# Will this change to a Trainium2 kernel pass its check?

The kernel runs 3 model parts in a row (nomic, lumina, bloom560) on the 8 cores of one Trainium2 chip. It is written with Tile and Bass and kept as a source tree under src/, which a build step joins into one file. The check builds it, runs it in the instruction-level simulator with the race detector on, and compares the outputs with a reference. The source before the change passes.

## The change

~~~diff
--- a/src/bloom/first.py
+++ b/src/bloom/first.py
@@ -5,7 +5,7 @@
 from src.lumina.mod import mod
 def gate_up(k):
     nc, pe, act, dve = k.nc, k.pe, k.act, k.dve
-    x = k.at("l_h2")[:, 0, :].rearrange("p (b j) -> p b j", b=LKB)
+    x = k.at("l_h2_0")[:, 0, :].rearrange("p (b j) -> p b j", b=LKB)
     ps = [k.bank(i)[:, 0:64].rearrange("p (f t) -> p f t", f=FB) for i in range(2)]
     pe.wait(k.free[0], k.free[1])
     for out, w in zip(ps, (k.t["l_gate"], k.t["l_up"])):
--- a/src/common/exchange.py
+++ b/src/common/exchange.py
@@ -1,10 +1,15 @@
 from contextlib import ExitStack
-ALL = [list(range(8))]
-GATHER, ROWS, SCATTER = ("R p c -> S p R c", "repeat"), ("R p c -> S (R p) c", "repeat"), ("R p s f -> s p R f", "rearrange")
+from concourse.libnrt import PhysicalAddress, get_dma_mask_from_physical, logical_to_physical_core_id
+from concourse.mybir import EngineType
+CORES = 8
+ALL = [list(range(CORES))]
+GATHER, SCATTER = ("R p c -> S p R c", "repeat"), ("R p s f -> s p R f", "rearrange")
+FIRST = ("to core 0", None)
 GROUPS = (
-    {"mod": ("l_mod", GATHER), "n_mix": ("n_recv", SCATTER), "z": ("l_zs", GATHER), "y0": ("y0_rows", ROWS)},
-    {"l_mix": ("l_recv", SCATTER), "x16": ("b_x16s", GATHER), "h2": ("l_h2", GATHER), "b_part0": ("b_px", GATHER), "b_mix": ("b_every", GATHER)},
-    {"b_parts": ("b_parts", GATHER), **{f"rs{c}": (f"l_sum{c}", SCATTER) for c in range(3)}, **{f"y1_{c}": (f"y1_rows{c}", ROWS) for c in range(3)}},
+    {"mod": ("l_mod", GATHER), "n_mix": ("n_recv", SCATTER), "z": ("l_zs", GATHER), "y0": ("y0_rows", FIRST)},
+    {"l_mix": ("l_recv", SCATTER), "x16": ("b_x16s", GATHER), **{f"h2_{q}": (f"l_h2_{q}", GATHER) for q in range(4)},
+     "b_part0": ("b_px", GATHER), "b_mix": ("b_every", GATHER)},
+    {"b_parts": ("b_parts", GATHER), **{f"rs{c}": (f"l_sum{c}", SCATTER) for c in range(3)}, **{f"y1_{c}": (f"y1_rows{c}", FIRST) for c in range(3)}},
 )
 class Exchange:
     def __init__(self, k, dram):
@@ -17,9 +22,31 @@
         self.cc = self.stack.enter_context(self.k.tc.collective(replica_groups=ALL, shared_outs=list(self.outs.values()), sems=len(self.outs)))
     def send(self, name, src):
         pattern, form = self.transfers[name][1]
-        out, sem = self.outs[name], self.cc.sems[list(self.transfers).index(name)]
+        out, sem = self._out_and_sem(name)
         inc = self.cc.remote_dma_broadcast_einops(out, src, remote_sem=sem, **{form: pattern})
         self.cc.wait_inc(sem, inc, acquire=[out])
+    def send_to_first(self, name, src):
+        out, sem = self._out_and_sem(name)
+        n = src.shape[0]
+        for arm in self.k.tc.SwitchCoreId([EngineType.Pool]):
+            rank = arm.logical % CORES
+            if rank == 0:
+                self.cc.wait_inc(sem, sum(_mask(arm, r).bit_count() for r in range(1, CORES)), acquire=[out])
+            else:
+                to = _address(arm, 0)
+                self.cc.remote_dma(out[n * rank : n * rank + n, :], src, remote_sem=sem, pid=to.pnc, routing_id=to.rid, dma_engine_mask=_mask(arm, rank))
+    def _out_and_sem(self, name):
+        return self.outs[name], self.cc.sems[list(self.transfers).index(name)]
     def close(self):
         self.stack.close()
+def _physical(arm, rank):
+    return logical_to_physical_core_id(arm.logical - arm.logical % CORES + rank, int(arm) // 128)
+def _address(arm, rank):
+    return PhysicalAddress.from_phys(_physical(arm, rank))
+def _mask(arm, rank):
+    return get_dma_mask_from_physical(_physical(arm, rank), _physical(arm, 0))
+def on_first(k, engine):
+    for arm in k.tc.SwitchCoreId([engine]):
+        if arm.logical % CORES == 0:
+            yield
 
--- a/src/common/plan.py
+++ b/src/common/plan.py
@@ -20,8 +20,8 @@
     second = lumina.work(heads["qT"].at, end(heads))
     low = bloom.persist(end(second))
     third = bloom.work(end(low))
-    h = pack(ring[f"ring{KEPT.stop}"].at, ("l_recv", (128, 8, 192), BF), ("l_h2", (128, 8, 1536), BF))
-    parts = pack(h["l_h2"].at, *((f"l_sum{c}", (128, 8, 512), BF) for c in range(3)))
+    h = pack(ring[f"ring{KEPT.stop}"].at, ("l_recv", (128, 8, 192), BF), *((f"l_h2_{q}", (128, 8, 384), BF) for q in range(4)))
+    parts = pack(h["l_h2_0"].at, *((f"l_sum{c}", (128, 8, 512), BF) for c in range(3)))
     assert end(first) <= ring["ring0"].at and end(third) <= ring[f"ring{KEPT.start}"].at and end(parts) <= SLAB
     out = [const, kept, recv1, recv2, heads, first, second, low, third, ring, h, parts]
     assert sum(map(len, out)) == len(set().union(*out)), "two buffers of one name"
--- a/src/lumina/ffn.py
+++ b/src/lumina/ffn.py
@@ -6,24 +6,24 @@
     k.t["l_units"] = units
     k.t["l_gate"], k.t["l_up"] = (lambda b, f, n=n: units[n][b // 4][:, b % 4, f * 128 : f * 128 + 128] for n in ("gate", "up"))
     k.t["l_down"] = lambda b, o: units["down"][o // 4][:, b, o % 4 * 128 : o % 4 * 128 + 128]
-def tokens(k, b, a):
-    return k.at("l_h2")[:].rearrange("p r (b j) -> p r b j", b=KB)[:, 4 * a : 4 * a + 4, b, :]
 def hidden(k, steps, side):
     nc, pe, act, dve = k.nc, k.pe, k.act, k.dve
-    for f, a in steps:
-        i = a
+    for q, f in steps:
+        i = f % 2
         banks, done = (4 + i, 6 + i), []
+        x = k.at(f"l_h2_{q}")[:].rearrange("p r (b j) -> p b r j", b=KB)
         for bank, w in zip(banks, (k.t["l_gate"], k.t["l_up"])):
+            ps = k.bank(bank)[:, 0:256]
             pe.wait(k.free[bank])
             for b in range(KB):
-                inst = nc.tensor.matmul(k.bank(bank), w(b, f), tokens(k, b, a), start=b == 0, stop=b == KB - 1)
+                inst = nc.tensor.matmul(ps, w(b, f), x[:, b], start=b == 0, stop=b == KB - 1)
             done.append(pe.tick(inst))
             if bank == banks[0]:
-                t = act.do([done[0], k.t.get(f"l_tanh{i}")], nc.scalar.activation, k.at(f"l_tanh{i}")[:], k.bank(bank), TANH, scale=0.5)
-                s = k.free[bank] = k.t[f"l_tanh{i}"] = dve.do([t], nc.vector.scalar_tensor_tensor, k.at(f"l_silu{i}")[:], k.at(f"l_tanh{i}")[:], 1.0, k.bank(bank), ADD, MUL)
+                t = act.do([done[0], k.t.get(f"l_tanh{i}")], nc.scalar.activation, k.at(f"l_tanh{i}")[:], ps, TANH, scale=0.5)
+                s = k.free[bank] = k.t[f"l_tanh{i}"] = dve.do([t], nc.vector.scalar_tensor_tensor, k.at(f"l_silu{i}")[:], k.at(f"l_tanh{i}")[:], 1.0, ps, ADD, MUL)
             next(side, None)
-        cols = slice(512 * a, 512 * a + 512)
-        k.free[banks[1]] = k.t["l_hid"] = dve.do([s, done[1]], nc.vector.scalar_tensor_tensor, k.at("l_hid")[:, f, cols], k.at(f"l_silu{i}")[:], 0.5, k.bank(banks[1]), MUL, MUL)
+        cols = slice(256 * q, 256 * q + 256)
+        k.free[banks[1]] = k.t["l_hid"] = dve.do([s, done[1]], nc.vector.scalar_tensor_tensor, k.at("l_hid")[:, f, cols], k.at(f"l_silu{i}")[:], 0.5, ps, MUL, MUL)
 def down(k, c, side):
     nc, pe, act, dve = k.nc, k.pe, k.act, k.dve
     part = k.at(f"l_part{c % 2}")
@@ -36,8 +36,8 @@
                 inst = nc.tensor.matmul(k.bank(bank), k.t["l_down"](b, 4 * c + i), k.at("l_hid")[:, b, 512 * a : 512 * a + 512], start=b == 0, stop=b == FB - 1)
             done = pe.tick(inst)
             lane, copy = (act, nc.scalar.copy) if a else (dve, nc.vector.tensor_copy)
-            dst = part[:, 4 * a : 4 * a + 4, i, :]
-            k.free[bank] = lane.do([done], copy, dst, k.bank(bank).rearrange("p (r j) -> p r j", r=4))
+            dst = part[:, :, i, 64 * a : 64 * a + 64].rearrange("p r (q j) -> p q r j", q=2)
+            k.free[bank] = lane.do([done], copy, dst, k.bank(bank).rearrange("p (q r j) -> p q r j", q=2, r=8))
             next(side, None)
     k.stream.release(k.t["l_units"]["down"][c], done)
 def rows(k, c):
--- a/src/lumina/oproj.py
+++ b/src/lumina/oproj.py
@@ -4,6 +4,8 @@
 from src.common.norm import Norm
 from src.lumina.config import EPS, KB, OWN
 from src.lumina.mod import mod
+def quarters(ap):
+    return ap.rearrange("p (q j) -> p q j", q=4)
 def transpose_mix(k):
     nc, pe = k.nc, k.pe
     flat = k.at("l_recv")[:].rearrange("p r e -> p (r e)")
@@ -22,7 +24,8 @@
     nc, pe, act, dve = k.nc, k.pe, k.act, k.dve
     keys(k, range(8), 2)
     transpose_mix(k)
-    x, xT, xb, mT = k.at("l_res"), k.at("l_xT"), k.at("l_xb"), k.at("l_mT")
+    x, xT, mT = k.at("l_res"), k.at("l_xT"), k.at("l_mT")
+    xb = k.at("l_xb")[:].rearrange("p q b j -> p b q j")
     w, gate = Weights(k, "l_o", 3, 4, 512), mod(k, 2)
     norm = Norm(k, x, k.at("l_c"), k.at("l_sq"), k.at("l_ln")[:], k.at("l_r")[:], KB, OWN, 3, EPS, (6, 7))
     pe.wait(*k.t["l_mT"].values())
@@ -35,10 +38,10 @@
         if o % 4 == 3:
             w.release(done)
         if o:
-            norm.add(o - 1, xb[:, o - 1, :], cast)
+            norm.add(o - 1, xb[:, o - 1], cast)
         ready = k.free[b] = dve.do([done], nc.vector.scalar_tensor_tensor, x[:, o, :], k.bank(b)[:, 0:OWN], gate[:, o : o + 1], xT[:, o % 6, :], MUL, ADD)
-        cast = act.do([ready], nc.scalar.copy, xb[:, o, :], x[:, o, :])
-    norm.add(KB - 1, xb[:, KB - 1, :], cast)
+        cast = act.do([ready], nc.scalar.copy, xb[:, o], quarters(x[:, o, :]))
+    norm.add(KB - 1, xb[:, KB - 1], cast)
     norm.center(ready)
     k.act.do([], nc.scalar.copy, k.at("b_x16")[:], x[:, 0:8, 0:16])
     dve.wait(norm.rstd())
@@ -48,5 +51,5 @@
     for b in range(KB):
         scaled = dve.tick(nc.vector.scalar_tensor_tensor(c[:, b, :], c[:, b, :], scale[:, b : b + 1], norm.r, MUL, MUL))
         act.wait(scaled)
-        k.t["l_xb"][b] = act.tick(nc.scalar.activation(xb[:, b, :], c[:, b, :], IDENT, bias=shift[:, b : b + 1]))
+        k.t["l_xb"][b] = act.tick(nc.scalar.activation(xb[:, b], quarters(c[:, b, :]), IDENT, bias=shift[:, b : b + 1]))
 
--- a/src/lumina/plan.py
+++ b/src/lumina/plan.py
@@ -19,10 +19,10 @@
     )
     attn = pack(at, ("l_pT0", (128, KT, 512), BF), ("l_pT1", (128, KT, 512), BF), ("b_keys", (128, 16, 2, 4, 64), BF))
     tail = pack(
-        heads, ("l_res", (128, KB, OWN), F32), ("l_xb", (128, KB, OWN), BF), ("l_c", (128, KB, OWN), F32),
-        *((f"l_{n}{i}", (128, 512), F32) for i in range(2) for n in ("tanh", "silu")), ("l_hid", (128, 4, 1024), BF),
+        heads, ("l_res", (128, KB, OWN), F32), ("l_xb", (128, 4, KB, 32), BF), ("l_c", (128, KB, OWN), F32),
+        *((f"l_{n}{i}", (128, 256), F32) for i in range(2) for n in ("tanh", "silu")), ("l_hid", (128, 4, 1024), BF),
     )
-    over = pack(tail["l_tanh0"].at, ("l_mT", (128, KB, OWN), BF), ("l_sq", (128, KB, OWN), BF))
+    over = pack(tail["l_hid"].at, ("l_mT", (128, KB, OWN), BF), ("l_sq", (128, KB, OWN), BF))
     assert tail["l_hid"].end <= attn["b_keys"].at and tail["l_res"].end <= at
     down = pack(attn["b_keys"].at, *((f"l_part{i}", (128, 8, 4, 128), BF) for i in range(2)))
     last = pack(tail["l_c"].at, ("l_yT", (128, KB, OWN), BF), *((f"l_rows{c}", (128, 512), BF) for c in range(CHUNKS)))
--- a/src/nomic/inputs.py
+++ b/src/nomic/inputs.py
@@ -24,9 +24,9 @@
         k.t["n_own"] = sem.tick(nc.sync.dma_start(own[64:80, i, :], x[bass.ds(pid * 16 + 128 * i, 16), :]))
 def load_tables(k):
     nc, sem = k.nc, Load(k.tc, "n_tab")
-    h = nc.scalar.partition_id() // 4
+    h = nc.gpsimd.partition_id() // 4
     cos, sin = k.at("n_cos"), k.at("n_sin")
     for i, hh in enumerate((h, 1 - h)):
-        load_rows(nc.scalar, sem, cos[:, 5 * i : 5 * i + 5, :], k.ins["nomic_cos"], hh, [(0, 4), (4, 5)])
-        k.t["n_tab"] = load_rows(nc.scalar, sem, sin[:, 5 * i : 5 * i + 5, 1, :], k.ins["nomic_sin"], hh, [(0, 4), (4, 5)])
+        load_rows(nc.gpsimd, sem, cos[:, 5 * i : 5 * i + 5, :], k.ins["nomic_cos"], hh, [(0, 4), (4, 5)])
+        k.t["n_tab"] = load_rows(nc.gpsimd, sem, sin[:, 5 * i : 5 * i + 5, 1, :], k.ins["nomic_sin"], hh, [(0, 4), (4, 5)])
 
--- a/src/schedule.py
+++ b/src/schedule.py
@@ -1,10 +1,11 @@
+from concourse.mybir import EngineType
 from src.bloom import attend as b_attend
 from src.bloom import cache, final, first, setup
 from src.bloom import ffn as b_ffn
 from src.common import consts, heads
 from src.common.arena import SLAB
 from src.common.core import Core
-from src.common.exchange import Exchange
+from src.common.exchange import Exchange, on_first
 from src.common.names import BF
 from src.common.plan import loads, whole
 from src.common.section import section
@@ -17,11 +18,11 @@
 from src.nomic import attend, ffn, inputs, oproj, output, qkv
 def nomic(k, ex):
     with section(k, "nomic_qkv"):
+        k.stream.feed(2, k.act)
         inputs.load_x(k)
-        k.stream.feed(2, k.act)
-        inputs.load_tables(k)
         k.nc.scalar.preload_act_table_set(k.EXP_LN)
         consts.fill(k)
+        inputs.load_tables(k)
         consts.load(k)
         heads.fill(k)
         k.stream.feed()
@@ -48,7 +49,8 @@
         fold.bias(k, 6)
         l_inputs.tables(k)
         output.run(k)
-    ex.send("y0", k.at("n_y0")[:].rearrange("p h c -> p (h c)"))
+    ex.send_to_first("y0", k.at("n_y0")[:].rearrange("p h c -> p (h c)"))
+    store_own_y0(k)
 def lumina(k, ex):
     with section(k, "lumina_qkv"):
         l_qkv.run(k)
@@ -62,8 +64,10 @@
     ex.send("l_mix", k.at("l_mix")[:])
     with section(k, "lumina_oproj"):
         l_oproj.run(k)
-    ex.send("h2", k.at("l_xb")[:].rearrange("p b c -> p (b c)"))
-    ex.send("x16", k.at("b_x16")[:].rearrange("p b t -> p (b t)"))
+    for q in range(4):
+        ex.send(f"h2_{q}", k.at("l_xb")[:, q, :, :].rearrange("p b j -> p (b j)"))
+        if q == 0:
+            ex.send("x16", k.at("b_x16")[:].rearrange("p b t -> p (b t)"))
     with section(k, "bloom_keys"):
         setup.run(k, 1)
         cache.keys(k, range(8, 16), 2)
@@ -74,15 +78,17 @@
         l_ffn.hidden(k, [(0, 0)], iter(()))
         first.down(k)
     ex.send("b_part0", k.at("b_part0")[:].rearrange("p b t -> p (b t)"))
+    steps = [(q, f) for q in range(4) for f in range(4)][1:]
     with section(k, "lumina_hidden1"):
-        l_ffn.hidden(k, [(0, 1)], iter(()))
+        l_ffn.hidden(k, steps[:2], iter(()))
         side = b_attend.steps(k)
-        l_ffn.hidden(k, [(1, 0), (1, 1), (2, 0), (2, 1)], side)
-        assert next(side, True), "bloom's attention has steps left"
+        l_ffn.hidden(k, steps[2:9], side)
+        for _ in side:
+            pass
     ex.send("b_mix", k.at("b_mix")[:])
     with section(k, "lumina_hidden2"):
         side = b_ffn.steps(k)
-        l_ffn.hidden(k, [(3, 0), (3, 1)], side)
+        l_ffn.hidden(k, steps[9:], side)
         for _ in side:
             pass
     ex.next_group()
@@ -100,15 +106,24 @@
 def finish(k, ex, c):
     with section(k, f"lumina_rows{c}"):
         l_ffn.rows(k, c)
-    ex.send(f"y1_{c}", k.at(f"l_rows{c}")[:])
-    rows = ex.outs[f"y1_{c}"].rearrange("(r h j) c -> r h j c", r=8, h=2)
+    ex.send_to_first(f"y1_{c}", k.at(f"l_rows{c}")[:])
+    rows, out = ex.outs[f"y1_{c}"].rearrange("(r h j) c -> r h j c", r=8, h=2), k.outs[1][:, 512 * c : 512 * c + 512]
     for h in range(2):
-        k.nc.sync.dma_start(k.outs[1][512 * h : 512 * h + 512, 512 * c : 512 * c + 512].rearrange("(r j) c -> r j c", r=8), rows[:, h, :, :])
+        k.nc.scalar.dma_start(out[512 * h : 512 * h + 64, :], k.at(f"l_rows{c}")[64 * h : 64 * h + 64, :])
+    for _ in on_first(k, EngineType.SP):
+        for h in range(2):
+            k.nc.sync.dma_start(out[512 * h + 64 : 512 * h + 512, :].rearrange("(r j) c -> r j c", r=7), rows[1:, h, :, :])
+def store_own_y0(k):
+    out, y0 = k.outs[0], k.at("n_y0")
+    for h in range(2):
+        k.nc.scalar.dma_start(out[256 + 512 * h : 320 + 512 * h, :], y0[0:64, h, :])
+        k.nc.scalar.dma_start(out[128 * h : 128 * h + 16, :], y0[64:80, h, :])
 def store_y0(k, rows):
     rows, out = rows.rearrange("(r j) (h c) -> r j h c", r=8, h=2), k.outs[0]
-    for h in range(2):
-        k.nc.scalar.dma_start(out[256 + 512 * h : 768 + 512 * h, :].rearrange("(r j) c -> r j c", r=8), rows[:, 0:64, h, :])
-        k.nc.scalar.dma_start(out[128 * h : 128 * h + 128, :].rearrange("(r j) c -> r j c", r=8), rows[:, 64:80, h, :])
+    for _ in on_first(k, EngineType.SP):
+        for h in range(2):
+            k.nc.sync.dma_start(out[320 + 512 * h : 768 + 512 * h, :].rearrange("(r j) c -> r j c", r=7), rows[1:, 0:64, h, :])
+            k.nc.sync.dma_start(out[128 * h + 16 : 128 * h + 128, :].rearrange("(r j) c -> r j c", r=7), rows[1:, 64:80, h, :])
 def run(tc, ins, outs):
     nc = tc.nc
     base = (nc.sbuf_base + 31) // 32 * 32
~~~

## Review

The change splits l_h2 into four tiles, moves memory overlays and sends y0 and y1 rows to core 0 only. Which order does src/schedule.py give the sections, sends and stores before the change?

~~~text
$ cat -n src/schedule.py | sed -n '18,97p'
18	def nomic(k, ex):
19	    with section(k, "nomic_qkv"):
20	        inputs.load_x(k)
21	        k.stream.feed(2, k.act)
22	        inputs.load_tables(k)
23	        k.nc.scalar.preload_act_table_set(k.EXP_LN)
24	        consts.fill(k)
25	        consts.load(k)
26	        heads.fill(k)
27	        k.stream.feed()
28	        k.pe.wait(k.t["const"])
29	        qkv.run(k)
30	        consts.table(k, 4)
31	        mod.silu(k)
32	        k.nc.scalar.preload_act_table_set(k.EXP_LN)
33	        mod.product(k, 5)
34	        fold.fill(k)
35	    ex.send("mod", k.at("l_own")[:])
36	    with section(k, "nomic_attention"):
37	        attend.run(k)
38	    ex.send("n_mix", k.at("n_send")[:])
39	    with section(k, "nomic_tail"):
40	        heads.clear_max(k)
41	        oproj.run(k)
42	        ffn.run(k)
43	        k.nc.scalar.preload_act_table_set(k.EXP_LN)
44	        z.run(k)
45	    ex.send("z", k.at("l_z")[:].rearrange("p b c -> p (b c)"))
46	    with section(k, "nomic_rows"):
47	        l_inputs.load(k)
48	        fold.bias(k, 6)
49	        l_inputs.tables(k)
50	        output.run(k)
51	    ex.send("y0", k.at("n_y0")[:].rearrange("p h c -> p (h c)"))
52	def lumina(k, ex):
53	    with section(k, "lumina_qkv"):
54	        l_qkv.run(k)
55	    y0 = ex.outs["y0"]
56	    ex.next_group()
57	    store_y0(k, y0)
58	    with section(k, "lumina_attention"):
59	        setup.load(k)
60	        cache.load(k)
61	        l_attend.run(k)
62	    ex.send("l_mix", k.at("l_mix")[:])
63	    with section(k, "lumina_oproj"):
64	        l_oproj.run(k)
65	    ex.send("h2", k.at("l_xb")[:].rearrange("p b c -> p (b c)"))
66	    ex.send("x16", k.at("b_x16")[:].rearrange("p b t -> p (b t)"))
67	    with section(k, "bloom_keys"):
68	        setup.run(k, 1)
69	        cache.keys(k, range(8, 16), 2)
70	def lumina_ffn_and_bloom(k, ex):
71	    with section(k, "lumina_hidden0"):
72	        l_ffn.take(k)
73	        first.gate_up(k)
74	        l_ffn.hidden(k, [(0, 0)], iter(()))
75	        first.down(k)
76	    ex.send("b_part0", k.at("b_part0")[:].rearrange("p b t -> p (b t)"))
77	    with section(k, "lumina_hidden1"):
78	        l_ffn.hidden(k, [(0, 1)], iter(()))
79	        side = b_attend.steps(k)
80	        l_ffn.hidden(k, [(1, 0), (1, 1), (2, 0), (2, 1)], side)
81	        assert next(side, True), "bloom's attention has steps left"
82	    ex.send("b_mix", k.at("b_mix")[:])
83	    with section(k, "lumina_hidden2"):
84	        side = b_ffn.steps(k)
85	        l_ffn.hidden(k, [(3, 0), (3, 1)], side)
86	        for _ in side:
87	            pass
88	    ex.next_group()
89	    ex.send("b_parts", k.at("b_part")[:])
90	    for c in range(3):
91	        side = final.steps(k) if c == 1 else iter(())
92	        with section(k, f"lumina_down{c}"):
93	            l_ffn.down(k, c, side)
94	        ex.send(f"rs{c}", k.at(f"l_part{c % 2}")[:].rearrange("p r i j -> p r (i j)"))
95	        if c == 1:
96	            k.nc.sync.dma_start(k.outs[2][:, :], k.at("b_y2")[:])
97	        if c:
~~~

The order was shown: y0 is sent, lumina_qkv runs, next_group follows, then store_y0. Where does section wait, and what does it do to queues, DMAs and memory between sections?

~~~text
$ cat -n src/common/section.py | sed -n '1,80p'
1	from contextlib import contextmanager
2	@contextmanager
3	def section(k, name):
4	    done = {}
5	    with k.tc.tile_critical(name=name, done=done):
6	        k.arena.used.clear()
7	        yield
8	        k.pool.wait(k.pe.now, k.act.now, k.dve.now, k.pool.now)
9	        k.nc.gpsimd.nop().then_inc(k.mark, 1)
10	        done[k.mark, 1] = [t[:] for t in k.arena.used.values()]
~~~

A section ends with a pool wait and a mark over arena.used. Which bytes does lumina's plan give to the tail, over, down and last tiles?

~~~text
$ cat -n src/lumina/plan.py | sed -n '1,60p'
1	from src.common.arena import end, pack
2	from src.common.names import BF, F32
3	from src.common.stream import matrix
4	from src.lumina.config import KB, KT, OWN
5	CHUNKS = 3
6	def persist(at):
7	    return pack(
8	        at, ("l_cond", (128, 2, 12), F32), ("l_c12", (128, 12), BF), ("l_own", (128, 9), F32), ("l_mod", (128, 8, 9), F32), ("l_scale", (128, 2, 12), F32),
9	        ("l_shift", (128, 12), BF), ("l_w", (128, 6, 576), BF), ("l_wt", (128, 576), F32), ("l_bias", (33, 576), BF), ("l_ones", (33, 128), BF),
10	        ("l_xT", (128, 6, OWN), BF), ("l_ln", (128, OWN), F32), ("l_r", (128, OWN), F32),
11	    )
12	def work(heads, at):
13	    front = pack(
14	        at, ("l_c6", (128, 6, OWN), F32), ("l_sq6", (128, 6, OWN), BF), ("l_z", (128, 6, OWN), BF),
15	        ("l_cos", (128, KT, 32), BF), ("l_sin", (128, KT, 32), BF), ("l_gain", (128, 2, 64), BF), ("l_tabs", (128, 2, 2, KT, 64), BF),
16	        *((f"l_{n}{i}", s, t) for i in range(2) for n, s, t in (
17	            ("raw", (128, 6, 64), BF), ("ra", (128, 6, 64), BF), ("rb", (128, 6, 64), BF), ("rot", (128, 6, 64), BF),
18	            ("sqh", (128, 6, 64), BF), ("ss", (128, 6), F32), ("lnh", (128, 6), F32), ("rs", (128, 6), F32))),
19	    )
20	    attn = pack(at, ("l_pT0", (128, KT, 512), BF), ("l_pT1", (128, KT, 512), BF), ("b_keys", (128, 16, 2, 4, 64), BF))
21	    tail = pack(
22	        heads, ("l_res", (128, KB, OWN), F32), ("l_xb", (128, KB, OWN), BF), ("l_c", (128, KB, OWN), F32),
23	        *((f"l_{n}{i}", (128, 512), F32) for i in range(2) for n in ("tanh", "silu")), ("l_hid", (128, 4, 1024), BF),
24	    )
25	    over = pack(tail["l_tanh0"].at, ("l_mT", (128, KB, OWN), BF), ("l_sq", (128, KB, OWN), BF))
26	    assert tail["l_hid"].end <= attn["b_keys"].at and tail["l_res"].end <= at
27	    down = pack(attn["b_keys"].at, *((f"l_part{i}", (128, 8, 4, 128), BF) for i in range(2)))
28	    last = pack(tail["l_c"].at, ("l_yT", (128, KB, OWN), BF), *((f"l_rows{c}", (128, 512), BF) for c in range(CHUNKS)))
29	    return {**front, **attn, **tail, **over, **down, **last}
30	def loads_mod(ins):
31	    w = ins["lumina_w_mod"]
32	    return [("l_wmod", (128, 4, 384), [(0, w[u * 512 : u * 512 + 512, c * 384 : c * 384 + 384])]) for c in range(3) for u in range(3)]
33	def loads(ins):
34	    qkv = []
35	    for u in range(4):
36	        rows = slice(u * 384, u * 384 + 384)
37	        qkv.append(("l_qkv", (128, 3, 576), [(192 * i, ins[f"lumina_w_{n}"][rows, :]) for i, n in enumerate("kvq")]))
38	    ffn = [unit for n in ("gate", "up", "down") for unit in matrix(f"l_{n}", ins[f"lumina_w_{n}"], 4, 512)]
39	    return qkv, matrix("l_o", ins["lumina_w_o"], 4, 512), ffn
~~~

Before the change l_mT and l_sq overlay l_tanh0 on. How does the common plan place the slab, ring and the h tiles?

~~~text
$ cat -n src/common/plan.py | sed -n '1,60p'
1	from src.bloom import plan as bloom
2	from src.common.arena import SLAB, end, pack
3	from src.common.names import BF, F32
4	from src.lumina import plan as lumina
5	from src.nomic import plan as nomic
6	SLOTS, KEPT = 28, range(9, 21)
7	def whole():
8	    const = pack(0, ("ident", (128, 128), BF), ("ones", (128, 128), BF), ("rows", (128, 128), BF), ("table", (128, 128), F32), ("eps", (128, 2), F32))
9	    kept = lumina.persist(end(const))
10	    recv1 = pack(end(kept), ("l_zs", (128, 8, 768), BF), ("n_recv", (96, 8, 160), BF))
11	    recv2 = pack(
12	        end(kept), ("b_x16s", (128, 8, 128), F32), ("b_px", (128, 8, 128), F32), ("b_every", (128, 8, 16), BF), ("l_mix", (128, 8, 192), BF), ("b_parts", (128, 8, 128), F32),
13	    )
14	    heads = pack(
15	        max(end(recv1), end(recv2)), ("qT", (128, 3, 1024), BF), ("kT", (128, 3, 1280), BF), ("v", (128, 10, 3, 65), BF),
16	        *((f"{n}{i}", s, t) for i in range(2) for n, s, t in (("part", (128, 4, 3), F32), ("negm", (128, 4), BF), ("recip", (128, 4), F32))),
17	    )
18	    ring = pack(SLAB - SLOTS * 4096, *((f"ring{i}", (128, 2048), BF) for i in range(SLOTS)))
19	    first = nomic.work(end(heads))
20	    second = lumina.work(heads["qT"].at, end(heads))
21	    low = bloom.persist(end(second))
22	    third = bloom.work(end(low))
23	    h = pack(ring[f"ring{KEPT.stop}"].at, ("l_recv", (128, 8, 192), BF), ("l_h2", (128, 8, 1536), BF))
24	    parts = pack(h["l_h2"].at, *((f"l_sum{c}", (128, 8, 512), BF) for c in range(3)))
25	    assert end(first) <= ring["ring0"].at and end(third) <= ring[f"ring{KEPT.start}"].at and end(parts) <= SLAB
26	    out = [const, kept, recv1, recv2, heads, first, second, low, third, ring, h, parts]
27	    assert sum(map(len, out)) == len(set().union(*out)), "two buffers of one name"
28	    return {**const, **kept, **recv1, **recv2, **heads, **first, **second, **low, **third, **ring, **h, **parts}
29	def loads(ins):
30	    n_qkv, n_o, n_ffn = nomic.loads(ins)
31	    l_qkv, l_o, l_ffn = lumina.loads(ins)
32	    return n_qkv + lumina.loads_mod(ins) + n_o + n_ffn[:18] + l_qkv + n_ffn[18:], l_o + l_ffn + bloom.loads(ins)
~~~

The parts tiles overlay l_h2; the plans above fix the byte placement. The exchange code in the diff shows wait_inc with an acquire on each receive buffer. Where in lib are remote_dma, wait_inc, SwitchCoreId and the collective defined?

~~~text
$ grep -rnE 'def (remote_dma|wait_inc|SwitchCoreId|collective|remote_dma_broadcast_einops|tile_critical|get_dma_mask_from_physical|logical_to_physical_core_id|from_phys|_remote)' lib/concourse
(library or docs, not printed)
~~~

The grep pointed to tile.py 727, 1108, 2110, 2266 and 2623. Hazards: sharing of l_mT, l_sq with l_hid; the core 0 count for y0 and y1; SP reads of y0_rows against the acquire. What does wait_inc order?

~~~text
$ cat -n lib/concourse/tile.py | sed -n '720,799p'
(library or docs, not printed)
~~~

wait_inc may differ by arm of SwitchCoreId and the join pads the other arms, so y0 readers after the join stay ordered. How much does one point-to-point send add, against the bit_count sum that core 0 waits for? What does get_dma_mask_from_physical return for a pair of cores, and in which argument order?

~~~text
$ cat -n lib/concourse/libnrt.py | sed -n '675,740p'
(library or docs, not printed)
~~~

libnrt.py 702 to 709 takes source then destination, the order of the diff; no increment was shown. Which lines in lib or docs tie a remote semaphore count to the number of bits in the DMA mask?

~~~text
$ grep -rnE '(mask.*bit_count|popcount|per (set )?bit|engines? in (the|its) .*mask)' lib/concourse
(library or docs, not printed)
~~~

Several library kernels sum mask bit_count; the comment at rdh_allgather.py line 210, on a semaphore-only notify, says that the remote semaphore gains one for each engine in the mask. Does Norm.add accept a strided four-by-32 view and wait before squares and sums?

~~~text
$ cat -n src/common/norm.py | sed -n '1,70p'
1	from src.common.names import ADD, EXP, LN, MUL, SQUARE
2	class Norm:
3	    def __init__(self, k, x, c, sq, ln, r, nb, width, group, eps, banks):
4	        self.k, self.x, self.c, self.sq, self.ln, self.r = k, x, c, sq, ln, r
5	        self.nb, self.width, self.group, self.eps = nb, width, group, eps
6	        self.banks = banks
7	        self.sum, self.var = (k.bank(b)[:, 0:width] for b in banks)
8	    def add(self, b, xb, ticket):
9	        k = self.k
10	        k.pe.wait(ticket, k.free[self.banks[0]] if b == 0 else None)
11	        inst = k.nc.tensor.matmul(self.sum, k.ones, xb, start=b == 0, stop=b == self.nb - 1)
12	        self.summed = k.pe.tick(inst)
13	    def deviations(self, ready):
14	        k, n, g = self.k, self.nb * 128, self.group
15	        k.dve.wait(ready, self.summed)
16	        self.centered, self.squared = {}, {}
17	        for b in range(0, self.nb, g):
18	            mean = self.sum.unsqueeze(1).to_broadcast([128, g, self.width])
19	            self.centered[b] = k.dve.tick(k.nc.vector.scalar_tensor_tensor(self.c[:, b : b + g, :], mean, -1.0 / n, self.x[:, b : b + g, :], MUL, ADD))
20	            self.squared[b] = k.act.do([self.centered[b]], k.nc.scalar.activation, self.sq[:, b : b + g, :], self.c[:, b : b + g, :], SQUARE)
21	        k.free[self.banks[0]] = self.centered[b]
22	    def squares_of(self, b):
23	        k = self.k
24	        k.pe.wait(self.squared[b], k.free[self.banks[1]] if b == 0 else None)
25	        for i in range(b, b + self.group):
26	            inst = k.nc.tensor.matmul(self.var, k.ones, self.sq[:, i, :], start=i == 0, stop=i == self.nb - 1)
27	        self.squares = k.pe.tick(inst)
28	    def center(self, ready):
29	        self.deviations(ready)
30	        for b in range(0, self.nb, self.group):
31	            self.squares_of(b)
32	    def rstd(self):
33	        k = self.k
34	        k.act.wait(self.squares)
35	        done = k.act.tick(k.nc.scalar.activation(self.ln, self.var, LN, scale=1.0 / (self.nb * 128), bias=k.eps[self.eps]))
36	        k.free[self.banks[1]] = done
37	        k.act.wait(done)
38	        return k.act.tick(k.nc.scalar.activation(self.r, self.ln, EXP, scale=-0.5))
~~~

Norm.add passes the view straight to a matmul that waits for its cast ticket, and line 15 holds later work for the sum, so that hazard is closed. What rules does SwitchCoreId set for arms, joins and sends?

~~~text
$ cat -n lib/concourse/tile.py | sed -n '2620,2699p'
(library or docs, not printed)
~~~

SwitchCoreId lines 2645 to 2648: the join brings each slot to its maximum over the arms. Which waits and units does lumina's feed-forward hold, and which banks does rows read?

~~~text
$ cat -n src/lumina/ffn.py | sed -n '1,58p'
1	from src.common.names import ADD, BF, MUL, TANH
2	from src.lumina.config import FB, KB, OWN
3	from src.lumina.mod import mod
4	def take(k):
5	    units = {n: [k.stream.take(f"l_{n}") for _ in range(3)] for n in ("gate", "up", "down")}
6	    k.t["l_units"] = units
7	    k.t["l_gate"], k.t["l_up"] = (lambda b, f, n=n: units[n][b // 4][:, b % 4, f * 128 : f * 128 + 128] for n in ("gate", "up"))
8	    k.t["l_down"] = lambda b, o: units["down"][o // 4][:, b, o % 4 * 128 : o % 4 * 128 + 128]
9	def tokens(k, b, a):
10	    return k.at("l_h2")[:].rearrange("p r (b j) -> p r b j", b=KB)[:, 4 * a : 4 * a + 4, b, :]
11	def hidden(k, steps, side):
12	    nc, pe, act, dve = k.nc, k.pe, k.act, k.dve
13	    for f, a in steps:
14	        i = a
15	        banks, done = (4 + i, 6 + i), []
16	        for bank, w in zip(banks, (k.t["l_gate"], k.t["l_up"])):
17	            pe.wait(k.free[bank])
18	            for b in range(KB):
19	                inst = nc.tensor.matmul(k.bank(bank), w(b, f), tokens(k, b, a), start=b == 0, stop=b == KB - 1)
20	            done.append(pe.tick(inst))
21	            if bank == banks[0]:
22	                t = act.do([done[0], k.t.get(f"l_tanh{i}")], nc.scalar.activation, k.at(f"l_tanh{i}")[:], k.bank(bank), TANH, scale=0.5)
23	                s = k.free[bank] = k.t[f"l_tanh{i}"] = dve.do([t], nc.vector.scalar_tensor_tensor, k.at(f"l_silu{i}")[:], k.at(f"l_tanh{i}")[:], 1.0, k.bank(bank), ADD, MUL)
24	            next(side, None)
25	        cols = slice(512 * a, 512 * a + 512)
26	        k.free[banks[1]] = k.t["l_hid"] = dve.do([s, done[1]], nc.vector.scalar_tensor_tensor, k.at("l_hid")[:, f, cols], k.at(f"l_silu{i}")[:], 0.5, k.bank(banks[1]), MUL, MUL)
27	def down(k, c, side):
28	    nc, pe, act, dve = k.nc, k.pe, k.act, k.dve
29	    part = k.at(f"l_part{c % 2}")
30	    pe.wait(k.t["l_hid"])
31	    for i in range(4):
32	        for a in range(2):
33	            bank = 4 + (2 * i + a) % 4
34	            pe.wait(k.free[bank])
35	            for b in range(FB):
36	                inst = nc.tensor.matmul(k.bank(bank), k.t["l_down"](b, 4 * c + i), k.at("l_hid")[:, b, 512 * a : 512 * a + 512], start=b == 0, stop=b == FB - 1)
37	            done = pe.tick(inst)
38	            lane, copy = (act, nc.scalar.copy) if a else (dve, nc.vector.tensor_copy)
39	            dst = part[:, 4 * a : 4 * a + 4, i, :]
40	            k.free[bank] = lane.do([done], copy, dst, k.bank(bank).rearrange("p (r j) -> p r j", r=4))
41	            next(side, None)
42	    k.stream.release(k.t["l_units"]["down"][c], done)
43	def rows(k, c):
44	    nc, pe, act, dve = k.nc, k.pe, k.act, k.dve
45	    parts, gate, x, yT = k.at(f"l_sum{c}"), mod(k, 5), k.at("l_res"), k.at("l_yT")
46	    pe.wait(k.free[3])
47	    for r in range(8):
48	        inst = nc.tensor.matmul(k.bank(3), k.ident, parts[:, r, :], start=r == 0, stop=r == 7)
49	    dve.wait(pe.tick(inst))
50	    ps = k.bank(2, BF)[:, 0:512]
51	    pe.wait(k.free[2])
52	    for i in range(4):
53	        o = 4 * c + i
54	        ready = dve.do([], nc.vector.scalar_tensor_tensor, yT[:, o, :], k.bank(3)[:, i * OWN : i * OWN + OWN], gate[:, o : o + 1], x[:, o, :], MUL, ADD)
55	        turned = pe.do([ready], nc.tensor.transpose, ps[:, i * 128 : i * 128 + 128], yT[:, o, :], k.ident)
56	    k.free[3] = ready
57	    k.free[2] = act.do([turned], nc.scalar.copy, k.at(f"l_rows{c}")[:], ps)
~~~

Hidden waits per bank ticket, and quarters of 256 columns match down's 2 by 8 by 32 split. Which banks and tickets does bloom's first part use around hidden step zero, and which tokens does it take?

~~~text
$ cat -n src/bloom/first.py | sed -n '1,45p'
1	from src.bloom.config import KB
2	from src.common.names import ADD, MUL, TANH, X
3	from src.lumina.config import FB
4	from src.lumina.config import KB as LKB
5	from src.lumina.mod import mod
6	def gate_up(k):
7	    nc, pe, act, dve = k.nc, k.pe, k.act, k.dve
8	    x = k.at("l_h2")[:, 0, :].rearrange("p (b j) -> p b j", b=LKB)
9	    ps = [k.bank(i)[:, 0:64].rearrange("p (f t) -> p f t", f=FB) for i in range(2)]
10	    pe.wait(k.free[0], k.free[1])
11	    for out, w in zip(ps, (k.t["l_gate"], k.t["l_up"])):
12	        for f in range(FB):
13	            for b in range(LKB):
14	                inst = nc.tensor.matmul(out[:, f, :], w(b, f), x[:, b, 0:16], start=b == 0, stop=b == LKB - 1)
15	        done = pe.tick(inst)
16	    t, s = k.at("b_gu")[:, 0], k.at("b_gu")[:, 1]
17	    tanh = act.do([done], nc.scalar.activation, t, ps[0], TANH, scale=0.5)
18	    silu = k.free[0] = dve.do([tanh], nc.vector.scalar_tensor_tensor, s, t, 1.0, ps[0], ADD, MUL)
19	    k.t["b_hid"] = k.free[1] = dve.do([silu], nc.vector.scalar_tensor_tensor, k.at("b_hid")[:], s, 0.5, ps[1], MUL, MUL)
20	def down(k):
21	    nc, pe = k.nc, k.pe
22	    ps = k.bank(2)[:, 0:128].rearrange("p (b t) -> p b t", b=KB)
23	    pe.wait(k.t["b_hid"], k.free[2])
24	    for o in range(KB):
25	        for b in range(FB):
26	            inst = nc.tensor.matmul(ps[:, o, :], k.t["l_down"](b, o), k.at("b_hid")[:, b, :], start=b == 0, stop=b == FB - 1)
27	    k.free[2] = k.dve.do([pe.tick(inst)], nc.vector.tensor_copy, k.at("b_part0")[:], ps)
28	def x(k):
29	    nc, dve = k.nc, k.dve
30	    flat = k.at("b_part0")[:].rearrange("p b t -> p (b t)")
31	    done = dve.do([], nc.vector.tensor_reduce, flat, k.at("b_px")[:].rearrange("p r c -> p c r"), X, ADD)
32	    gate = mod(k, 5)[:, 0:KB].unsqueeze(2).to_broadcast([128, KB, 16])
33	    done = dve.do([done], nc.vector.tensor_tensor, k.at("b_x16")[:], k.at("b_part0")[:], gate, MUL)
34	    res = k.at("b_x16s")[:, 0, :].rearrange("p (b t) -> p b t", b=KB)
35	    return dve.do([done], nc.vector.tensor_tensor, k.at("b_x")[:], k.at("b_x16")[:], res, ADD)
~~~

first uses x[:, b, 0:16], inside quarter 0. The compared cores were not shown. Does the changed kernel pass?

## Verdict

1. Quarters: l_h2_0 to l_h2_3 take 4 x 6144 bytes, the same 24576 as l_h2. The steps cover all 16 quarter and block pairs. down unfolds (q r j) = 2 x 8 x 32 into columns 64a + 32q + j. first.py line 14 reads tokens 0 to 15, inside quarter 0. Closed.
2. Overlay: l_mT and l_sq (6144 bytes) lie inside l_hid (8192 bytes). Section marks over arena.used separate their sections; Tile's treatment of overlapping names was not read. Likely safe.
3. Norm passes the strided view to one matmul behind its cast ticket (norm.py lines 10 to 15). Closed.
4. y0 and y1: seven senders and core 0 use the same masks; the comment at rdh_allgather.py line 210, on a semaphore-only notify, counts one increment for each engine in the mask, likely true of these sends too. The own and remote row ranges are disjoint.
5. Open: whether outputs of cores 1 to 7 are compared. Rows of other cores are no longer stored there, which weighs most; the design for core 0 alone makes a pass likely.

Forecast: passes.

## The check

~~~text
tile_stack_nomic_lumina_bloom560.py: 44 modules, 1530 lines
Relative error of output 0 in the simulator: 3.198e-03
Relative error of output 1 in the simulator: 3.837e-03
Relative error of output 2 in the simulator: 5.371e-03
1 passed
~~~

## What the pass rests on

The changed kernel passed with all three outputs within about 5.4e-03. One point that the pass rests on is the arrival count of core 0 in send_to_first. What does the check report when that count leaves out one of the seven senders?

In send_to_first core 0 declares the sum of the mask bits of cores 1 to 7 as the arrivals on the slot of y0 and of each y1 chunk. That full sum holds the SP reads of y0_rows and y1_rows until each of the seven sends has landed. Without the term of core 7, increments that leave out one of the senders may meet the wait while that send is still writing, and the race detector should report this on core 0 as a wait that different increments can satisfy.

~~~diff
--- a/src/common/exchange.py
+++ b/src/common/exchange.py
@@ -31,7 +31,7 @@
         for arm in self.k.tc.SwitchCoreId([EngineType.Pool]):
             rank = arm.logical % CORES
             if rank == 0:
-                self.cc.wait_inc(sem, sum(_mask(arm, r).bit_count() for r in range(1, CORES)), acquire=[out])
+                self.cc.wait_inc(sem, sum(_mask(arm, r).bit_count() for r in range(1, CORES - 1)), acquire=[out])
             else:
                 to = _address(arm, 0)
                 self.cc.remote_dma(out[n * rank : n * rank + n, :], src, remote_sem=sem, pid=to.pnc, routing_id=to.rid, dma_engine_mask=_mask(arm, rank))
~~~

Likely a semaphore race on core 0: the race detector reports SemaphoreRace on the collective slot of y0, because the shortened count can be met by different sets of the seven senders' increments.

~~~text
tile_stack_nomic_lumina_bloom560.py: 44 modules, 1530 lines
E   concourse.bass_interp.WorkerRaceCondition: Worker process crashed during simulation: 1 (exit code 1)
E   Worker 1 raised bass_rust.SemaphoreRace: SP (I-22802) waits for semaphore $138 collective_3_88 >= 72, which can be met by core 6 (I-2456) (incremented it to 8), core 2 (I-2462) (incremented it to 24), core 5 (I-2459) (incremented it to 32), core 7 (I-2457) (incremented it to 40), core 3 (I-2463) (incremented it to 56), core 1 (I-2461) (incremented it to 72) and also by core 2 (I-2462) (incremented it to 24), core 5 (I-2459) (incremented it to 32), core 7 (I-2457) (incremented it to 40), core 3 (I-2463) (incremented it to 56), core 1 (I-2461) (incremented it to 72), core 4 (I-2458) (incremented it to 80): on hardware the wait may pass after either.
1 failed
~~~

## Why

In src/common/exchange.py, send_to_first declares on core 0, for y0 and each y1 chunk, the mask bits of cores 1 to 7 together, with acquire=[out]; SP stores in src/schedule.py read those buffers. The changed kernel passed with that sum. With core 7's term removed, the run failed with SemaphoreRace: an SP wait for collective_3_88 >= 72 could be met by increments that left out core 4, and also by increments that left out core 6. The message does not name the transfer. That run isolates the count; the l_h2 quarters, the l_mT and l_sq placement and the gpsimd table load were not tested separately. In these runs, waits declared with the increment of the whole transfer, returned by the broadcast or summed over the senders, held, while a sum one sender short failed.

Read before the verdict: src/schedule.py:18-97, src/common/section.py:1-80, src/lumina/plan.py:1-60, src/common/plan.py:1-60, lib/concourse/tile.py:720-799, lib/concourse/libnrt.py:675-740, src/common/norm.py:1-70, lib/concourse/tile.py:2620-2699, src/lumina/ffn.py:1-58, src/bloom/first.py:1-45.
